# Will this change to a Trainium2 kernel pass its check?

The kernel runs 3 model parts in a row (sana, mpt1b, qwenmoe) on the 8 cores of one Trainium2 chip. It is written with Tile and Bass and kept as a source tree under src/, which a build step joins into one file. The check builds it, runs it in the instruction-level simulator with the race detector on, and compares the outputs with a reference. The source before the change passes.

## The change

~~~diff
--- a/src/mpt1b/order.py
+++ b/src/mpt1b/order.py
@@ -14,11 +14,13 @@
     def mixed(t):
         X[t] = [scores.turned(e, c, m, t, h, S[t][h]) for h in range(2)]
         here[t] = mix.mixed(e, c, m, t, X[t])
+    M[0] = columns.merged(e, c, m, 0, x[0])
     for t in range(3):
-        M[t] = columns.merged(e, c, m, t, x[t])
         QK[t] = qkv.queries_keys(e, c, m, t, x[t], k.gw_qkv, M[t], [lambda: scored(t - 1)] if t else [])
         if t:
             load(2 * t - 2), load(2 * t - 1)
+        if t < 2:
+            M[t + 1] = columns.merged(e, c, m, t + 1, x[t + 1])
         qkv.values(e, m, t, M[t], [lambda: mixed(t - 1)] if t else [])
     scored(2)
     def residual(t, *calls):
@@ -26,30 +28,30 @@
         C[t] = columns.centred(e, m, 3 + t, m.x2[:, t, :], y)
     send = lambda t: x2.__setitem__(t, columns.send(e, c, m, 3 + t, m.x2T[t], C[t]))
     residual(0)
+    k.gw_up = prepare.fold(e, m, "up", [Gm])
+    send(0)
     mixed(2)
-    residual(1, lambda: send(0))
-    k.gw_up = prepare.fold(e, m, "up", [Gm])
-    send(1)
-    residual(2)
+    residual(1)
+    residual(2, lambda: send(1))
     k.y0.finish()
     return x2, send
 def mlp_tiles(k, x2, send):
     e, c, m, q, gw = k.e, k.c, k.m, k.q, k.gw_up
     for i in range(4, 8):
         prepare.load_down(e, m, k.ins, i, [])
-    k.H = []
+    k.H, k.keys = [], []
     def hidden(t, *calls):
         e.nc.scalar.preload_act_table_set(k.ROOTS)
         k.H.append(up.hidden(e, c, m, t, x2[t], gw, columns.merged(e, c, m, 3 + t, x2[t]), calls))
-    send(2)
-    hidden(0)
+    hidden(0, lambda: send(2))
     qprep.load_query(e, q, k.ins, [])
     for i in range(4):
         qprep.load_keys(e, q, k.ins, i, [])
     qprep.load_weights(e, q, k.ins, [])
     hidden(1)
-    part = down.parts(e, m, 0, up.turned(e, c, m, 0, k.H[0]))
-    hidden(2)
+    keys = lambda *parts: [k.keys.append(qprep.turn_keys(e, c, q, i)) for i in parts]
+    part = down.parts(e, m, 0, up.turned(e, c, m, 0, k.H[0]), [[], [lambda: keys(0, 1)], [lambda: keys(2, 3)], [lambda: keys(4, 5)]])
+    hidden(2, lambda: keys(6, 7))
     k.read = [e.pe.at()]
     return down.summed(e, c, m, 0, part)
 def home(k, t, y):
--- a/src/qwenmoe/order.py
+++ b/src/qwenmoe/order.py
@@ -1,10 +1,7 @@
-from src.qwenmoe import mix, prepare, rope, scores, soften, tokens
+from src.qwenmoe import mix, rope, scores, soften, tokens
 class Steps:
     def __init__(self, k, x):
-        self.k, self.x, self.turned = k, x, []
-    def keys(self):
-        for _ in range(4):
-            self.turned.append(prepare.turn_keys(self.k.e, self.k.c, self.k.q, len(self.turned)))
+        self.k, self.x = k, x
     def project(self):
         e, c, q, k = self.k.e, self.k.c, self.k.q, self.k
         ready, root = tokens.scaled(e, c, q, k.more, self.x, k.read)
@@ -12,7 +9,7 @@
     def query(self):
         self.qT = rope.query(self.k.e, self.k.c, self.k.q)
     def score(self):
-        self.st = scores.scores(self.k.e, self.k.q, self.turned[6:], self.qT)
+        self.st = scores.scores(self.k.e, self.k.q, self.k.keys[6:], self.qT)
     def soften(self):
         e, c, q = self.k.e, self.k.c, self.k.q
         self.p, self.diag = soften.softened(e, q, [scores.turned_scores(e, c, q, self.st), q.own])
--- a/src/schedule.py
+++ b/src/schedule.py
@@ -49,7 +49,7 @@
         qprep.load_out(e, q, self.ins, [])
         e.nc.scalar.preload_act_table_set(self.ROOTS)
         s, h = qwenmoe.Steps(self, self.tokens), up.turned(e, c, m, 1, self.H[1])
-        here = down.parts(e, m, 1, h, [[], [s.project], [s.keys, s.keys], [s.query, s.score]])
+        here = down.parts(e, m, 1, h, [[], [s.project], [], [s.query, s.score]])
         h = up.turned(e, c, m, 2, self.H[2])
         self.part = down.parts(e, m, 2, h, [[s.soften], [s.weigh], [s.mix, lambda: mpt1b.last(self, 1, here)], []])
         self.y2.send(q.y2_all[:], q.y2[:], [oproj.output(e, c, q, s.here)])
~~~

## Review

The diff moves the turn_keys calls from qwenmoe Steps.keys into mlp_tiles, and it also moves columns.merged, columns.send and prepare.fold. This first look follows the name turn_keys from the diff: where are turn_keys, down.parts, columns.merged, columns.send, and fold defined, and which lines call turn_keys and down.parts?

~~~text
$ grep -rnE 'turn_keys|def parts|def merged|def send|def fold|def hidden|def centred|def turned|down\.parts|\.keys\b' src
src/mpt1b/down.py:4:def parts(e, m, t, ready, between=((),) * 4):
src/mpt1b/order.py:41:    def hidden(t, *calls):
src/mpt1b/order.py:51:    part = down.parts(e, m, 0, up.turned(e, c, m, 0, k.H[0]))
src/mpt1b/columns.py:5:def centred(e, m, i, x, ready):
src/mpt1b/columns.py:8:def send(e, c, m, i, dst, mark):
src/mpt1b/columns.py:18:def merged(e, c, m, i, arrived):
src/mpt1b/up.py:7:def hidden(e, c, m, t, arrived, gw, marks, meanwhile=()):
src/mpt1b/up.py:24:def turned(e, c, m, t, ready):
src/mpt1b/scores.py:18:def turned(e, c, m, t, h, ready):
src/mpt1b/prepare.py:51:def fold(e, m, which, ready):
src/mpt1b/qkv.py:29:def turned(e, c, m, t, ready):
src/qwenmoe/order.py:7:            self.turned.append(prepare.turn_keys(self.k.e, self.k.c, self.k.q, len(self.turned)))
src/qwenmoe/plan.py:7:        self.keys = a.place("qkeys", "W", 0, [P, PAIRS, 2, P], BF, 4, 6)
src/qwenmoe/scores.py:12:                last = pe.matmul(st[:, j, h, b:b + 1], q.keys[:, 2 * b + h, j, :], q.qT[:, h, b:b + 1], start=True, stop=True)
src/qwenmoe/scores.py:17:def turned_scores(e, c, q, ready):
src/qwenmoe/prepare.py:9:    e.stream.put(f"q_keys{k}", [cache(q.keys[:, 8 * k:8 * k + 8], I["qwenmoe_k_past"][4 * k:4 * k + 4, :, :, :])], after)
src/qwenmoe/prepare.py:21:def turn_keys(e, c, q, part):
src/qwenmoe/prepare.py:24:    blocks = q.keys[:].rearrange("p i j e -> p (i j) e")[:, 8 * part:8 * part + 8, :]
src/sana/inputs.py:18:def turned(e, c, p, gains, t, ready):
src/sana/up.py:8:def fold_up(e, p, ready):
src/sana/up.py:19:def merged(e, c, p, t, arrived):
src/sana/up.py:22:def hidden(e, c, p, t, arrived, gw, marks, soon=()):
src/sana/up.py:36:def send_hidden(e, c, p, t, ready):
src/sana/oproj.py:22:def send_residual(e, c, p, t, centred):
src/schedule.py:52:        here = down.parts(e, m, 1, h, [[], [s.project], [s.keys, s.keys], [s.query, s.score]])
src/schedule.py:54:        self.part = down.parts(e, m, 2, h, [[s.soften], [s.weigh], [s.mix, lambda: mpt1b.last(self, 1, here)], []])
src/common/outputs.py:13:    def send(self, src, ready):
src/common/outputs.py:32:    def send(self, dst, src, ready):
src/common/exchange.py:13:    def send(self, name, parts, slot, ready):
~~~

The grep gave the definitions, but of the calls only those of turn_keys and down.parts: turn_keys is at src/qwenmoe/prepare.py:21, down.parts at src/mpt1b/down.py:4, merged and send in src/mpt1b/columns.py, fold at src/mpt1b/prepare.py:51. This look, following turn_keys, reads src/qwenmoe/prepare.py: which banks, engines and waits does turn_keys use, what does it wait for from the stream, and what does it write?

~~~text
$ cat -n src/qwenmoe/prepare.py | sed -n '1,60p'
1	from src.common.consts import P
2	from src.common.ticks import wait
3	from src.qwenmoe.config import B, COLS
4	def rows_of(dst, w):
5	    return (dst, w[:, :].rearrange("(k p) n -> p k n", p=P))
6	def cache(dst, x):
7	    return (dst.rearrange("p i j e -> p i (j e)"), x.rearrange("b h (p j) e -> p (b h) (j e)", j=2))
8	def load_keys(e, q, I, k, after):
9	    e.stream.put(f"q_keys{k}", [cache(q.keys[:, 8 * k:8 * k + 8], I["qwenmoe_k_past"][4 * k:4 * k + 4, :, :, :])], after)
10	def load_query(e, q, I, after):
11	    e.stream.put("q_q", [rows_of(q.w_q[:], I["qwenmoe_w_q"])], after)
12	    e.stream.put("q_b", [(q.b3[:, COLS * i:COLS * i + COLS], I[f"qwenmoe_b_{n}"][:].unsqueeze(0).to_broadcast((B, COLS))) for i, n in enumerate("qkv")]
13	                 + [(q.cs[:, i, :], I[f"qwenmoe_{n}"][:, :].to_broadcast((B, 64))) for i, n in enumerate(("cos", "sin"))])
14	def load_out(e, q, I, after):
15	    e.stream.put("q_o", [rows_of(q.w_o[:], I["qwenmoe_w_o"])], after)
16	def load_weights(e, q, I, after):
17	    for i, n in enumerate("kv"):
18	        e.stream.put(f"q_{n}", [rows_of(q.w_kv[:, :, i, :], I[f"qwenmoe_w_{n}"])], after)
19	def load_values(e, q, I, after):
20	    e.stream.put("q_vals", [cache(q.vals[:], I["qwenmoe_v_past"][:, :, :, :])], after)
21	def turn_keys(e, c, q, part):
22	    nc, pe = e.nc, e.nc.tensor
23	    e.stream.wait(pe, f"q_keys{part // 2}")
24	    blocks = q.keys[:].rearrange("p i j e -> p (i j) e")[:, 8 * part:8 * part + 8, :]
25	    bank = e.turns.take(pe)
26	    for i in range(8):
27	        last = pe.transpose(bank.bf16[:, P * i:P * i + P], blocks[:, i, :], c.ident[:])
28	    eng, tick, copy = (nc.scalar, e.act, nc.scalar.copy) if part % 2 else (nc.vector, e.dve, nc.vector.tensor_copy)
29	    wait(eng, (e.pe, e.pe.mark(last)))
30	    k = tick.mark(copy(blocks.rearrange("p i e -> p (i e)"), bank.bf16))
31	    bank.free = ((tick, k),)
32	    return tick, k
~~~

The read answered: turn_keys waits on the q_keys stream, takes a bank from e.turns on the tensor engine, transposes eight blocks, and copies them back in place on scalar for odd parts and vector for even parts. This look follows down.parts from the diff: when does it run the callbacks in between, and which banks are live around them?

~~~text
$ cat -n src/mpt1b/down.py | sed -n '1,50p'
1	from src.common.consts import ALU
2	from src.common.ticks import wait
3	from src.mpt1b.config import COLS, HT
4	def parts(e, m, t, ready, between=((),) * 4):
5	    nc, pe = e.nc, e.nc.tensor
6	    e.stream.wait(pe, *m.down_loads)
7	    part, marks = m.part[t % 2], []
8	    wait(pe, ready)
9	    slot = e.exchange.slot()
10	    for n in range(4):
11	        for call in between[n]:
12	            call()
13	        bank = e.acc.take(pe)
14	        for k in range(HT):
15	            last = pe.matmul(bank.f32, m.hidT[t % 2][:, k, :], m.w_down[:, k, 512 * n:512 * n + 512], start=k == 0, stop=k == HT - 1)
16	        mark = e.pe.mark(last)
17	        eng, tick, copy = (nc.scalar, e.act, nc.scalar.copy) if n % 2 else (nc.vector, e.dve, nc.vector.tensor_copy)
18	        wait(eng, (e.pe, mark), m.part_free[t % 2])
19	        k = tick.mark(copy(part[:, 512 * n:512 * n + 512], bank.f32))
20	        bank.free = ((tick, k),)
21	        marks.append((tick, k))
22	    m.hidT_free[t % 2] = (e.pe, mark)
23	    here = e.exchange.send(f"part{t}", [(m.got[t][:], part[:], "rearrange", "R p (S n) -> S p R n")], slot, marks[2:])
24	    m.part_free[t % 2] = e.exchange.sent[slot].at()
25	    return here
26	def summed(e, c, m, t, arrived):
27	    nc, pe, v = e.nc, e.nc.tensor, e.nc.vector
28	    wait(pe, arrived)
29	    bank = e.acc.take(pe)
30	    out = bank.f32[:, 0:COLS]
31	    for r in range(8):
32	        last = pe.matmul(out, c.ident[:], m.got[t][:, r, :], start=r == 0, stop=r == 7)
33	    wait(v, (e.pe, e.pe.mark(last)))
34	    k = e.dve.mark(v.tensor_tensor(out=m.y1[:, t, :], in0=out, in1=m.x2[:, t, :], op=ALU.add))
35	    bank.free = ((e.dve, k),)
36	    return e.dve, k
~~~

The lines of src/qwenmoe/prepare.py showed that turn_keys takes its bank from e.turns and stores a tick in bank.free. This look follows the name turns: where is e.turns built, of how many banks and which, what does its take do with the free mark, and which other lines take banks from it or from its neighbours?

~~~text
$ grep -rnE 'turns|\.take\(|\.free\b|class .*Bank|bank\(' src
src/mpt1b/down.py:13:        bank = e.acc.take(pe)
src/mpt1b/down.py:20:        bank.free = ((tick, k),)
src/mpt1b/down.py:29:    bank = e.acc.take(pe)
src/mpt1b/down.py:35:    bank.free = ((e.dve, k),)
src/mpt1b/mix.py:4:    bank = e.acc.take(pe)
src/mpt1b/mix.py:15:    bank.free = ((e.act, k),)
src/mpt1b/columns.py:15:    bank.free = ((e.act, k),)
src/mpt1b/up.py:14:        bank = e.acc.take(pe)
src/mpt1b/up.py:22:        bank.free = ((e.act, k),)
src/mpt1b/up.py:31:    bank.free = ((e.dve, k),)
src/mpt1b/scores.py:9:    bank = e.side.take(nc.tensor)
src/mpt1b/scores.py:15:    bank.free = ((e.dve, k),)
src/mpt1b/scores.py:25:    bank.free = ((tick, k),)
src/mpt1b/prepare.py:58:        bank = e.side.take(nc.tensor)
src/mpt1b/prepare.py:63:        bank.free = ((e.dve, k),)
src/mpt1b/qkv.py:10:    bank = e.acc.take(pe)
src/mpt1b/qkv.py:18:    bank.free = ((e.act, k),)
src/mpt1b/qkv.py:22:    bank = e.acc.take(pe)
src/mpt1b/qkv.py:27:    bank.free = ((e.dve, k),)
src/mpt1b/qkv.py:36:    bank.free = ((e.dve, k),)
src/mpt1b/oproj.py:9:    bank = e.acc.take(nc.tensor)
src/mpt1b/oproj.py:14:    bank.free = ((e.dve, k),)
src/qwenmoe/tokens.py:11:    bank.free = ((e.dve, k),)
src/qwenmoe/tokens.py:21:    bank = e.side.take(nc.tensor)
src/qwenmoe/tokens.py:28:    bank.free = ((e.act, a),)
src/qwenmoe/tokens.py:36:    qk, val = e.acc.take(pe), e.acc.take(pe)
src/qwenmoe/tokens.py:44:    qk.free, val.free = ((e.dve, a),), ((e.dve, b),)
src/qwenmoe/mix.py:6:    bank = e.side.take(pe)
src/qwenmoe/mix.py:18:    bank.free = ((e.dve, k),)
src/qwenmoe/rope.py:29:    bank.free = ((e.dve, a),)
src/qwenmoe/soften.py:23:    bank.free = ((e.dve, k),)
src/qwenmoe/scores.py:7:    bank = e.side.take(pe)
src/qwenmoe/scores.py:15:    bank.free = ((e.dve, k),)
src/qwenmoe/scores.py:19:    bank = e.side.take(pe)
src/qwenmoe/scores.py:27:    bank.free = ((e.dve, k),)
src/qwenmoe/prepare.py:25:    bank = e.turns.take(pe)
src/qwenmoe/prepare.py:31:    bank.free = ((tick, k),)
src/qwenmoe/oproj.py:8:    bank = e.acc.take(pe)
src/qwenmoe/oproj.py:16:    bank.free = ((e.dve, k),)
src/sana/down.py:9:    bank = e.acc.take(nc.tensor)
(72 lines in all)
~~~

The lines showed that parts runs between[n] before it takes the acc bank for n, after the tensor engine's wait on ready, and the grep (cut at 40 lines) did not show where e.turns is built. The diff passes callbacks to up.hidden: at which point does src/mpt1b/up.py run them, and which bank is live then?

~~~text
$ cat -n src/mpt1b/up.py | sed -n '1,50p'
1	from src.common.consts import ACT
2	from src.common.project import project
3	from src.common.ticks import wait
4	from src.common.turn import turn
5	from src.mpt1b.columns import rows
6	from src.mpt1b.config import HT, ROWS, TILES
7	def hidden(e, c, m, t, arrived, gw, marks, meanwhile=()):
8	    nc, pe, s, r = e.nc, e.nc.tensor, e.nc.scalar, []
9	    i = TILES + t
10	    e.stream.wait(pe, *m.up_loads)
11	    wait(pe, arrived)
12	    for half in range(2):
13	        lo = 512 * half
14	        bank = e.acc.take(pe)
15	        def closing():
16	            wait(pe, gw, r[0])
17	            return [(m.rows[i][:], m.gw_up[:, lo:lo + 512])]
18	        last = project(pe, bank.f32, lambda k: m.x2T[t][:, k, :], lambda k: m.w_up[:, k, lo:lo + 512], ROWS, closing,
19	                       meanwhile if half else [lambda: r.append(rows(e, c, m, i, marks))])
20	        wait(s, (e.pe, e.pe.mark(last)), marks[1], m.hid_free[t % 2])
21	        k = e.act.mark(s.activation(out=m.hid[t % 2][:, lo:lo + 512], in_=bank.f32, func=ACT.Gelu_apprx_tanh, scale=m.tmp[i][:, 3:4]))
22	        bank.free = ((e.act, k),)
23	    return e.act, k
24	def turned(e, c, m, t, ready):
25	    hid = m.hid[t % 2]
26	    bank, mark = turn(e, c, [(hid[:, 128 * j:128 * j + 128], 128) for j in range(HT)], [ready])
27	    m.hid_free[t % 2] = mark
28	    v = e.nc.vector
29	    wait(v, mark, m.hidT_free[t % 2])
30	    k = e.dve.mark(v.tensor_copy(m.hidT[t % 2][:].rearrange("p j t -> p (j t)"), bank.bf16))
31	    bank.free = ((e.dve, k),)
32	    return e.dve, k
~~~

The diff interleaves residual, send, fold and merged in a new order, and the grep put columns.centred, send and merged in src/mpt1b/columns.py. This look reads that file: which buffers, slots and banks do centred, send and merged use, and do they depend on the order in which they are called?

~~~text
$ cat -n src/mpt1b/columns.py | sed -n '1,50p'
1	from src.common.norm import centre, merge, turn_rows
2	from src.common.ticks import wait
3	from src.common.turn import turn
4	from src.mpt1b.config import EPS_COL, TILES
5	def centred(e, m, i, x, ready):
6	    wait(e.nc.vector, ready, m.xc_free[i % 2])
7	    return centre(e, x, m.stat[i], m.xc[i % 2][:], m.own[:, i // TILES, :])
8	def send(e, c, m, i, dst, mark):
9	    nc, xc = e.nc, m.xc[i % 2]
10	    bank, turned = turn(e, c, [(xc[:, 0:128], 128), (xc[:, 128:256], 128)], [(e.dve, mark)])
11	    m.xc_free[i % 2] = turned
12	    slot = e.exchange.slot(nc.scalar)
13	    wait(nc.scalar, turned)
14	    k = e.act.mark(nc.scalar.copy(m.mine[slot][:], bank.bf16[:, 0:256].rearrange("p (j t) -> p j t", j=2)))
15	    bank.free = ((e.act, k),)
16	    return e.exchange.send(f"m{i}", [(m.stats[i][:], m.stat[i][:], "repeat", "R p s -> S p R s"),
17	                                     (dst[:], m.mine[slot][:], "repeat", "R p j t -> S p (R j) t")], slot, [(e.act, k), (e.dve, mark)])
18	def merged(e, c, m, i, arrived):
19	    wait(e.nc.vector, arrived, m.md_free[i % TILES])
20	    return merge(e, m.stats[i][:], c.eps[:, EPS_COL:EPS_COL + 1], m.tmp[i], m.md[i % TILES][:], m.tmp[i][:, 3:4], False)
21	def rows(e, c, m, i, marks):
22	    mark = turn_rows(e, c, m.md[i % TILES][:], m.rows[i][:], marks[:1])
23	    m.md_free[i % TILES] = mark
24	    return mark
~~~

The diff reorders the calls of src/mpt1b/order.py and the grep showed the old call at line 51 there. This look reads the whole order: what stands before and after the hunks, and when are the q_keys loads placed?

~~~text
$ cat -n src/mpt1b/order.py | sed -n '1,72p'
1	from src.mpt1b import columns, down, mix, oproj, prepare, qkv, scores, up
2	from src.qwenmoe import prepare as qprep
3	def attention(k, x):
4	    e, c, m = k.e, k.c, k.m
5	    Gm = prepare.make_G(e, m, k.more, "mpt1b_g_m", [m.G_read])
6	    for i in range(8, 16, 2):
7	        prepare.load_up(e, m, k.ins, i, i + 2, [e.pe.at()])
8	    prepare.load_out(e, m, k.ins, [])
9	    load = lambda i: prepare.load_down(e, m, k.ins, i, [*k.free_sana, e.pe.at()])
10	    QK, T, S, X, here, M, C, x2 = {}, {}, {}, {}, {}, {}, {}, {}
11	    def scored(t):
12	        T[t] = qkv.turned(e, c, m, t, QK[t])
13	        S[t] = [scores.scores(e, m, t, h, [T[t], k.alibi]) for h in range(2)]
14	    def mixed(t):
15	        X[t] = [scores.turned(e, c, m, t, h, S[t][h]) for h in range(2)]
16	        here[t] = mix.mixed(e, c, m, t, X[t])
17	    for t in range(3):
18	        M[t] = columns.merged(e, c, m, t, x[t])
19	        QK[t] = qkv.queries_keys(e, c, m, t, x[t], k.gw_qkv, M[t], [lambda: scored(t - 1)] if t else [])
20	        if t:
21	            load(2 * t - 2), load(2 * t - 1)
22	        qkv.values(e, m, t, M[t], [lambda: mixed(t - 1)] if t else [])
23	    scored(2)
24	    def residual(t, *calls):
25	        y = oproj.residual(e, m, t, k.p.y0[:, t + 1, 0:256], here[t], calls)
26	        C[t] = columns.centred(e, m, 3 + t, m.x2[:, t, :], y)
27	    send = lambda t: x2.__setitem__(t, columns.send(e, c, m, 3 + t, m.x2T[t], C[t]))
28	    residual(0)
29	    mixed(2)
30	    residual(1, lambda: send(0))
31	    k.gw_up = prepare.fold(e, m, "up", [Gm])
32	    send(1)
33	    residual(2)
34	    k.y0.finish()
35	    return x2, send
36	def mlp_tiles(k, x2, send):
37	    e, c, m, q, gw = k.e, k.c, k.m, k.q, k.gw_up
38	    for i in range(4, 8):
39	        prepare.load_down(e, m, k.ins, i, [])
40	    k.H = []
41	    def hidden(t, *calls):
42	        e.nc.scalar.preload_act_table_set(k.ROOTS)
43	        k.H.append(up.hidden(e, c, m, t, x2[t], gw, columns.merged(e, c, m, 3 + t, x2[t]), calls))
44	    send(2)
45	    hidden(0)
46	    qprep.load_query(e, q, k.ins, [])
47	    for i in range(4):
48	        qprep.load_keys(e, q, k.ins, i, [])
49	    qprep.load_weights(e, q, k.ins, [])
50	    hidden(1)
51	    part = down.parts(e, m, 0, up.turned(e, c, m, 0, k.H[0]))
52	    hidden(2)
53	    k.read = [e.pe.at()]
54	    return down.summed(e, c, m, 0, part)
55	def home(k, t, y):
56	    k.y1[t // 2].send(k.m.y1_all[t][:], k.m.y1[:, t, :], [y])
57	def last(k, t, here):
58	    home(k, t, down.summed(k.e, k.c, k.m, t, here))
~~~

The lines answered: in up.hidden the callbacks run in the second project, under a live acc bank; in columns.py, xc_free and exchange slots follow call order. Hazards: shared banks, exchange slots or counts in the new order, DVE blocking in early merged or fold, lost waits on keys. The take calls likely lead to src/common/banks.py: how are acc, side and turns formed, and what does take wait for?

~~~text
$ cat -n src/common/banks.py | sed -n '1,60p'
1	from src.common.consts import BF, F32
2	from src.common.ticks import wait
3	class Bank:
4	    def __init__(self, nc, es, i):
5	        self.t = es.enter_context(nc.psum_tensor(f"bank{i}", [128, 512], F32))
6	        self.free = ()
7	    @property
8	    def f32(self):
9	        return self.t[:]
10	    @property
11	    def bf16(self):
12	        return self.t[:].bitcast(BF)
13	class Ring:
14	    def __init__(self, banks):
15	        self.banks, self.i = list(banks), 0
16	    def take(self, pe):
17	        bank = self.banks[self.i % len(self.banks)]
18	        self.i += 1
19	        wait(pe, *bank.free)
20	        return bank
~~~

The lines answered half: take at src/common/banks.py:16-20 waits on the bank's last free mark and then hands it out, so a live bank is safe where its ring does not wrap inside one user; the ring sizes were not shown there. The diff moves send(0), send(1), send(2), and each goes through e.exchange at src/common/exchange.py:13: how do slots, send semaphores, and arrival counts depend on the order?

~~~text
$ cat -n src/common/exchange.py | sed -n '1,60p'
1	from src.common.ticks import Tick, wait
2	class Exchange:
3	    def __init__(self, tc, slots=4):
4	        self.tc, self.g = tc, tc.nc.gpsimd
5	        self.sent = [Tick(tc, f"sent{i}") for i in range(slots)]
6	        self.turn = 0
7	    def slot(self, *engines):
8	        i = self.turn % len(self.sent)
9	        self.turn += 1
10	        for eng in engines:
11	            wait(eng, self.sent[i].at())
12	        return i
13	    def send(self, name, parts, slot, ready):
14	        arrive = Tick(self.tc, f"arrive_{name}", fresh=True)
15	        wait(self.g, *ready)
16	        for dst, src, how, pattern in parts:
17	            op = self.g.remote_dma_broadcast_einops(dst, src, remote_sem=arrive.sem, local_sem=self.sent[slot].sem, **{how: pattern})
18	            arrive.n += op.ins.remote_sem_inc()
19	            self.sent[slot].n += self.g.remote_dma_broadcast_local_sem_inc
20	        return arrive.at()
21	    def finish(self):
22	        for tick in self.sent:
23	            wait(self.g, tick.at())
~~~

The lines answered: src/common/exchange.py:7-12 hands out four slots round robin and waits only on engines passed in; 14 makes a fresh arrival tick per name, so arrival counts cannot mix. The diff swaps send(0) with mixed(2), so their slots swap: who takes slots and waits on sent, which rings hold which banks, and where is gw_up placed?

~~~text
$ grep -rnE 'exchange\.(slot|sent|send)|\.sent\b|Ring\(|gw_up|G_read|mixed?_free|mine\b|xT_free' src
src/mpt1b/down.py:9:    slot = e.exchange.slot()
src/mpt1b/down.py:23:    here = e.exchange.send(f"part{t}", [(m.got[t][:], part[:], "rearrange", "R p (S n) -> S p R n")], slot, marks[2:])
src/mpt1b/down.py:24:    m.part_free[t % 2] = e.exchange.sent[slot].at()
src/mpt1b/mix.py:12:    slot = e.exchange.slot(nc.scalar)
src/mpt1b/mix.py:14:    k = e.act.mark(nc.scalar.copy(m.mine[slot][:], bank.f32[:, 0:256].rearrange("p (h t) -> p h t", h=2)))
src/mpt1b/mix.py:16:    return e.exchange.send(f"mmix{t}", [(m.mixT[t][:], m.mine[slot][:], "repeat", "R p j t -> S p (R j) t")], slot, [(e.act, k)])
src/mpt1b/order.py:5:    Gm = prepare.make_G(e, m, k.more, "mpt1b_g_m", [m.G_read])
src/mpt1b/order.py:31:    k.gw_up = prepare.fold(e, m, "up", [Gm])
src/mpt1b/order.py:37:    e, c, m, q, gw = k.e, k.c, k.m, k.q, k.gw_up
src/mpt1b/plan.py:6:    def __init__(self, e, small, mine):
src/mpt1b/plan.py:7:        a, self.mine = e.arena, mine
src/mpt1b/plan.py:46:        self.gw_up = s.put("mgw_up", [P, HIDDEN], BF, 3, 5)
src/mpt1b/columns.py:12:    slot = e.exchange.slot(nc.scalar)
src/mpt1b/columns.py:14:    k = e.act.mark(nc.scalar.copy(m.mine[slot][:], bank.bf16[:, 0:256].rearrange("p (j t) -> p j t", j=2)))
src/mpt1b/columns.py:16:    return e.exchange.send(f"m{i}", [(m.stats[i][:], m.stat[i][:], "repeat", "R p s -> S p R s"),
src/mpt1b/columns.py:17:                                     (dst[:], m.mine[slot][:], "repeat", "R p j t -> S p (R j) t")], slot, [(e.act, k), (e.dve, mark)])
src/mpt1b/up.py:17:            return [(m.rows[i][:], m.gw_up[:, lo:lo + 512])]
src/mpt1b/prepare.py:53:    w, gw, n, names = (m.w_qkv, m.gw_qkv, 3 * COLS, ("m_q", "m_k", "m_v")) if which == "qkv" else (m.w_up, m.gw_up, HIDDEN, m.up_loads)
src/mpt1b/prepare.py:64:    m.G_read = e.pe, last
src/qwenmoe/tokens.py:10:    k = e.dve.mark(v.tensor_copy(q.mine[:], src[:, :, :, 1]))
src/qwenmoe/tokens.py:12:    slot = e.exchange.slot()
src/qwenmoe/tokens.py:13:    return e.exchange.send("qx", [(q.xT[:], q.mine[:], "repeat", "R p j b -> S p (R j) b")], slot, [(e.dve, k)])
src/qwenmoe/mix.py:19:    return e.exchange.send("qmix", [(q.mixT[:], q.mix[:], "repeat", "R p j b -> S p (R j) b")], e.exchange.slot(), [(e.dve, k)])
src/qwenmoe/plan.py:17:        self.mine = s.put("qmine", [P, 2, B], BF, 4, 6)
src/qwenmoe/oproj.py:13:        last = pe.matmul(out[:, P * j:P * j + P], q.mine[:, j, :], c.ident[:], start=False, stop=j == 1, skip_group_check=True)
src/sana/mix.py:10:    slot = e.exchange.slot(s)
src/sana/mix.py:11:    mine, rest, dst = p.mine[slot], p.rest[slot], p.xt[t]
src/sana/mix.py:13:    s.copy(mine[:], bank.f32[:, 0:256].rearrange("p (j t) -> p j t", j=2))
src/sana/mix.py:16:    return e.exchange.send(f"mix{t}", [(dst[:, 0:16, :], mine[:], "repeat", "R p j t -> S p (R j) t"),
src/sana/order.py:59:    k.free_sana = [e.pe.at(), e.act.at(), e.dve.at(), *(s.at() for s in e.exchange.sent)]
src/sana/plan.py:40:        self.mine = [small.put(f"mine{i}", [P, 2, P], BF, 1, 3 if i else 4) for i in range(4)]
src/sana/columns.py:6:    slot = e.exchange.slot(engine)
src/sana/columns.py:9:    copy(p.mine[slot][:], bank.bf16[:, 0:256].rearrange("p (j t) -> p j t", j=2))
src/sana/columns.py:14:    return [(dst[:, 0:16, :], p.mine[slot][:], "repeat", "R p j t -> S p (R j) t"),
src/sana/up.py:40:    return e.exchange.send(f"hid{t}", spread(p, slot, p.xt[t]), slot, [m])
src/sana/oproj.py:27:    return e.exchange.send(f"x2{t}", [stats, *spread(p, slot, p.xt[4 + t])], slot, [m, (e.dve, centred)])
src/schedule.py:29:        self.m, self.q = MptPlan(e, self.shelf, p.mine), QwenPlan(e)
src/common/outputs.py:12:        self.sent, self.arrive = Tick(e.tc, f"{name}_sent"), Tick(e.tc, f"{name}_here", fresh=True)
src/common/outputs.py:20:                g.remote_dma(self.buf[r - 1, :, :], src, self.arrive.sem, self.sent.sem, peer.peer_pid, peer.peer_routing_id, few(peer.peer_dma_mask))
src/common/outputs.py:23:                g.sem_inc(self.sent.sem, ENGINES)
(61 lines in all)
~~~

The lines answered in part: slots in src/mpt1b/mix.py:12 and columns.py:12 are waited for on scalar, mine comes from src/sana/plan.py:40 with lifetimes 1 to 3 (slot 0 to 4), and gw_up is put at src/mpt1b/plan.py:46 with 3 to 5; rings were cut off. The diff moves fold ahead of send(0) and mixed(2): which shelf bytes can gw_up inherit from tiles that those calls still use?

~~~text
$ cat -n src/mpt1b/plan.py | sed -n '1,70p'
1	from src.common.arena import Shelf
2	from src.common.consts import BF, F32, P
3	from src.mpt1b.config import COLS, D, HIDDEN, HT, KT, T, TILES
4	LAST = (3, 3, 3, 4, 4, 5)
5	class Plan:
6	    def __init__(self, e, small, mine):
7	        a, self.mine = e.arena, mine
8	        self.w_qkv = a.place("mw_qkv", "M", 0, [P, KT, 3 * COLS], BF, 0, 3)
9	        self.w_o = a.place("mw_o", "M", 24576, [P, KT, COLS], BF, 0, 3)
10	        self.w_up = a.place("mw_up", "D", 20736, [P, KT, HIDDEN], BF, 1, 5)
11	        self.w_down = a.place("mw_down", "E", 0, [P, HT, D], BF, 3, 6)
12	        self.xT = [a.place(f"mxT{t}", "XT", 4608 * (5 + t), [P, KT, P], BF, 3, 3) for t in range(TILES)]
13	        self.x2T = [a.place(f"mx2T{t}", "XT", 4608 * (5 + t), [P, KT, P], BF, 4, 4 + t // 2) for t in range(TILES)]
14	        self.mixT = [a.place(f"mmixT{t}", "XT", 4608 * (1 + t), [P, KT, P], BF, 3, 3 + t // 2) for t in range(TILES)]
15	        self.got = [a.place(f"mgot{t}", "XT", 4608 * (1 + t), [P, 8, COLS], BF, 4 + t // 2, 5 + t) for t in range(TILES)]
16	        self.y1_all = [a.place(f"y1_all{t}", "XT", 4608 * i, [P, 8, COLS], BF, 5 + t, 6 + t // 2) for t, i in enumerate((5, 1, 7))]
17	        self.part = [a.place(f"mpart{i}", "XT", 4608 * 4 * i, [P, D], BF, 4, 6) for i in range(2)]
18	        s, end = Shelf(a, "D", 8192), Shelf(a, "D", 53504)
19	        self.qkN = [s.put(f"mqkN{i}", [P, 2 * COLS], BF, 3, 3) for i in range(2)]
20	        self.vN = s.put("mvN", [P, TILES, COLS], BF, 3, 3)
21	        self.qkT = s.put("mqkT", [P, 4, T], BF, 3, 3)
22	        self.s = [s.put(f"ms{h}", [P, T], F32, 3, 3) for h in range(2)]
23	        self.p = [s.put(f"mp{h}", [P, T], BF, 3, 3) for h in range(2)]
24	        self.bias = end.put("mbias", [P, 2, T], F32, 1, 3)
25	        self.pT = [x.put(f"mpT{h}", [P, T], BF, 3, 3) for h, x in enumerate((s, end))]
26	        self.gap, self.hide = (a.place(f"m{n}", "D", 8192 + at, [P, w], F32, 1, 1) for n, at, w in (("gap", 0, T), ("hide", 1536, P)))
27	        s = Shelf(a, "D", 8192)
28	        self.hid = [s.put(f"mhid{i}", [P, HIDDEN], BF, 4, 6) for i in range(2)]
29	        self.hidT = [s.put(f"mhidT{i}", [P, HT, P], BF, 4, 6) for i in range(2)]
30	        s = small
31	        self.x2 = s.put("mx2", [P, TILES, COLS], F32, 3, 7)
32	        self.y1 = s.put("my1", [P, TILES, COLS], BF, 5, 7)
33	        self.xc = [s.put(f"mxc{i}", [P, COLS], BF, 2, 3 + i) for i in range(2)]
34	        self.own = s.put("mown", [P, 2, COLS], BF, 0, 4)
35	        self.slope_bf = s.put("mslope_bf", [P, 2], BF, 0, 2)
36	        self.slope = s.put("mslope", [P, 4], F32, 0, 2)
37	        self.stat = [s.put(f"mstat{i}", [P, 8], F32, 2, 3 + i // 5) for i in range(2 * TILES)]
38	        self.stats = [s.put(f"mstats{i}", [P, 8, 8], F32, 2, LAST[i]) for i in range(2 * TILES)]
39	        self.tmp = [s.put(f"mtmp{i}", [P, 8], F32, 2, LAST[i]) for i in range(2 * TILES)]
40	        self.red = [s.put(f"mred{h}", [P, 8], F32, 3, 3) for h in range(2)]
41	        self.md = [s.put(f"mmd{i}", [P, P], BF, 0, 4 + i // 2) for i in range(TILES)]
42	        self.rows = [s.put(f"mrows{i}", [P, P], BF, 2, LAST[i]) for i in range(2 * TILES)]
43	        self.G = s.put("mG", [P, 17, 32], BF, 0, 3)
44	        s = Shelf(a, "W", 24576)
45	        self.gw_qkv = s.put("mgw_qkv", [P, 3 * COLS], BF, 3, 3)
46	        self.gw_up = s.put("mgw_up", [P, HIDDEN], BF, 3, 5)
~~~

The lines answered: no tile put on small in src/mpt1b/plan.py starts in phase 4; gw_up at plan.py:46 lies on the W shelf beside gw_qkv, apart from the XT and D tiles of mixed(2). Following turns, side and ready: which banks form each ring, what does the qwenmoe scores wait for, and how does fold write gw_up?

~~~text
$ grep -rnE 'Ring\(|\bturns\b|\.side\b|wait\(pe, .*(ready|keys|turned|qT)|out=gw|gw\[|\.at\(\)\]|def (put|wait|mark|at|take)\b' src
src/mpt1b/down.py:8:    wait(pe, ready)
src/mpt1b/mix.py:6:        wait(pe, ready[h])
src/mpt1b/order.py:7:        prepare.load_up(e, m, k.ins, i, i + 2, [e.pe.at()])
src/mpt1b/order.py:9:    load = lambda i: prepare.load_down(e, m, k.ins, i, [*k.free_sana, e.pe.at()])
src/mpt1b/order.py:53:    k.read = [e.pe.at()]
src/mpt1b/scores.py:9:    bank = e.side.take(nc.tensor)
src/mpt1b/prepare.py:58:        bank = e.side.take(nc.tensor)
src/mpt1b/prepare.py:62:        k = e.dve.mark(nc.vector.tensor_copy(gw[:, lo:hi], out))
src/qwenmoe/tokens.py:21:    bank = e.side.take(nc.tensor)
src/qwenmoe/tokens.py:34:    wait(pe, ready)
src/qwenmoe/mix.py:6:    bank = e.side.take(pe)
src/qwenmoe/scores.py:6:    wait(pe, *keys, qT)
src/qwenmoe/scores.py:7:    bank = e.side.take(pe)
src/qwenmoe/scores.py:19:    bank = e.side.take(pe)
src/qwenmoe/scores.py:20:    wait(pe, ready)
src/qwenmoe/prepare.py:23:    e.stream.wait(pe, f"q_keys{part // 2}")
src/qwenmoe/prepare.py:25:    bank = e.turns.take(pe)
src/sana/mix.py:6:    wait(pe, *ready)
src/sana/mix.py:7:    bank = e.side.take(pe)
src/sana/inputs.py:20:    wait(pe, (e.dve, ready))
src/sana/order.py:29:    k.phase0 = [e.pe.at()]
src/sana/state.py:7:    bank, total = e.side.take(pe), e.side.take(pe)
src/sana/state.py:9:    wait(pe, *ready)
src/sana/up.py:12:    bank = e.side.take(nc.tensor)
src/sana/up.py:16:    m = e.dve.mark(nc.vector.tensor_copy(p.gw[:], out))
src/sana/up.py:29:        return [(p.rows[t][:], p.gw[:])]
src/common/turn.py:3:    bank = e.turns.take(e.nc.tensor)
src/common/norm.py:28:    bank = e.turns.take(nc.tensor)
src/common/arena.py:35:    def put(self, name, shape, dtype, first, last):
src/common/gains.py:20:        main, rest = e.turns.take(pe), e.side.take(pe)
src/common/banks.py:16:    def take(self, pe):
src/common/stream.py:18:    def put(self, name, pairs, after=(), queue="sp", piece=512):
src/common/stream.py:26:    def wait(self, engine, *names):
src/common/env.py:12:        self.acc = Ring(banks[0:4])
src/common/env.py:13:        self.turns = Ring(banks[4:6])
src/common/env.py:14:        self.side = Ring(banks[6:8])
src/common/env.py:15:        self.wide = Ring(banks[4:8])
src/common/ticks.py:4:    def mark(self, inst, by=1):
src/common/ticks.py:8:    def at(self, n=None):
src/common/ticks.py:10:def wait(engine, *marks):
~~~

The lines answered: src/common/env.py:12-14 gives acc banks 0-3, turns 4-5, side 6-7; qwenmoe/scores.py:6 waits on the tensor engine for the keys marks and qT; mpt1b/prepare.py:62 writes gw on vector under a mark. Left open: the body of src/common/stream.py, norm.py's merge, and the rest of fold. The question now: does the changed kernel pass?

## Verdict

1. The change issues merged(t+1) before values(t), fold before send(0) and mixed(2), send(1) inside residual(2), send(2) inside hidden(0), and turns the keys in parts(0) and hidden(2).
2. Banks: env.py:12-14 separates acc, turns and side; banks.py:16-20 waits on the last free mark. Transposes under a live acc bank therefore use other banks.
3. Keys: prepare.py:23 still waits for each load, and the loads are put before hidden(1). Parts 0 to 7 keep their order; copies alternate vector and scalar, so keys[6:] holds the last mark of each, and scores.py:6 waits for both.
4. Exchange: send(0) and mixed(2) swap slots. Both wait on scalar for the old send (columns.py:12, mix.py:12); arrival ticks are fresh per name (exchange.py:14). send(2) keeps its slot.
5. Memory: send(0) still precedes centred for tile 2, which reuses xc[1] and waits xc_free. md[0..2] are separate, with md_free waited (columns.py:19). gw_up lies on the W shelf, for phases 3 to 5 (plan.py:46), and hidden waits for gw (up.py:16).
6. Order: x2[t] is set before hidden(t) reads it, and each local wait names an earlier mark.
7. Open: the bodies of stream.wait, merge and fold were not read. The early fold weighs most; a fault there is unlikely, since its result carries a mark.

Forecast: passes.

## The check

~~~text
tile_stack_sana_mpt1b_qwenmoe.py: 49 modules, 1526 lines
Relative error of output 0 in the simulator: 2.710e-03
Relative error of output 1 in the simulator: 4.012e-03
Relative error of output 2 in the simulator: 4.808e-03
1 passed
~~~

## What the pass rests on

The verdict's run answered: the changed kernel passes with output errors of 2.7e-3 to 4.8e-3. In it, turn_keys takes the two turns banks in close succession, guarded by the free mark at src/qwenmoe/prepare.py:31. This look follows the wait call there to src/common/ticks.py: does wait or mark order more than the named tick, so that a missing free mark would be hidden?

~~~text
$ cat -n src/common/ticks.py | sed -n '1,40p'
1	class Tick:
2	    def __init__(self, tc, name, fresh=False):
3	        self.sem, self.n = tc.alloc_semaphore(name, fresh=fresh), 0
4	    def mark(self, inst, by=1):
5	        inst.then_inc(self.sem, by)
6	        self.n += by
7	        return self.n
8	    def at(self, n=None):
9	        return self, self.n if n is None else n
10	def wait(engine, *marks):
11	    for tick, n in marks:
12	        if n:
13	            engine.wait_ge(tick.sem, n)
~~~

The lines answered: src/common/ticks.py:10-13 makes each wait for a nonzero count a plain wait_ge on the named tick, and mark only increments, so wait and mark themselves add no further order. The turns ring has two banks, so part 2 takes the bank of part 0. This patch drops the free mark of turn_keys: does the race detector find the reuse?

The free mark at src/qwenmoe/prepare.py:31 makes the next taker of a turns bank wait until the scalar or vector copy has read the turned keys. The change packs keys(0, 1), keys(2, 3), keys(4, 5) and keys(6, 7) into parts(0) and hidden(2), and env.py:13 gives turns two banks. Without the mark, take waits on an older mark, so the transposes of part 2 can write the bank of part 0 while its vector copy reads it. The acc wait in between names an older scalar mark. That should be a data race.

~~~diff
--- a/src/qwenmoe/prepare.py
+++ b/src/qwenmoe/prepare.py
@@ -28,6 +28,5 @@
     eng, tick, copy = (nc.scalar, e.act, nc.scalar.copy) if part % 2 else (nc.vector, e.dve, nc.vector.tensor_copy)
     wait(eng, (e.pe, e.pe.mark(last)))
     k = tick.mark(copy(blocks.rearrange("p i e -> p (i e)"), bank.bf16))
-    bank.free = ((tick, k),)
     return tick, k
 
~~~

data race: the race detector likely reports a RaceCondition on PSUM bank 4 or 5, between a transpose on the tensor engine and the copy of an earlier keys part on vector or scalar.

~~~text
tile_stack_sana_mpt1b_qwenmoe.py: 49 modules, 1525 lines
E   concourse.bass_interp.WorkerRaceCondition: Worker process crashed during simulation: 2 (exit code 1), 3 (exit code 1), 4 (exit code 1), 6 (exit code 1), 7 (exit code 1)
E   Worker 2 raised bass_rust.PsumBankConflict: PSUM bank conflict (core 1): PE WRITE(bank5) and the earlier DVE READ(bank5) both use PSUM bank 5, partitions 0-31, and nothing orders them: the earlier instruction is DVE instruction #250 and engine PE is only synchronized with DVE instructions through #248. Two engines may not access one 2048-byte PSUM bank within the same 32-partition quadrant at the same time, reads included and whether or not their bytes overlap (here partitions 0-127 on DVE and 0-127 on PE): the bank is one single-ported RAM per partition and the hardware does not arbitrate. On trn2 the NEFF runs to completion and NRT reports TRAINIUM_NC_ERROR_TYPE_PSUM_COLLISION (NRT_EXEC_COMPLETED_WITH_ERR, code 1004), a colliding read can return corrupted data and a colliding Activation or DVE write is mostly dropped; measured for every pairing of a PE write, an Activation read or write and a DVE read or write in one block, clean across quadrants and across banks. Order the two with a semaphore wait, or put them on different banks. (neuron-cc's scheduler fences such pairs, in a
E   Prior Instruction I-2954 : DVE TensorCopy wait:S[t_pe]>=113 out=[dt.bfloat16@timed_kernel/qkeys_272_set:[[8192, 128], [1, 1024]]] in=[dt.bfloat16@bank5_set:[[1024, 128], [1, 1024]]]  update:S[t_dve]++1 layer=timed_kernel
E   Current Instruction I-2980 :  PE Matmult wait:S[t_dve]>=189 out=[dt.bfloat16@bank5_set:[[1024, 128], [1, 128]]] in=[dt.bfloat16@timed_kernel/ident_98_set:[[128, 128], [1, 128]], dt.bfloat16@timed_kernel/qkeys_272_set+2048:[[8192, 128], [1, 128]]] start_tensor_calc=True stop_tensor_calc=True is_transpose=True tile_size=(128, 128) tile_position=(0, 0)  layer=timed_kernel
E   Prior READ AP: PhysicalAccessPattern(ap=[[1024, 128], [1, 1024]], offset=0, dtype=dt.bfloat16, dynamic_ap_info=None, memref='bank5', memsetref='bank5_set', shape_register=None, bass_ap=None)
E   Current WRITE AP: PhysicalAccessPattern(ap=[[1024, 128], [1, 128]], offset=0, dtype=dt.bfloat16, dynamic_ap_info=None, memref='bank5', memsetref='bank5_set', shape_register=None, bass_ap=None)
E   Prior Instruction Traceback:
E     File "test_sim_stack_sana_mpt1b_qwenmoe.py", line 1161, in test_tile_stack_sana_mpt1b_qwenmoe
E       _rtest()
E     File "test_sim_stack_sana_mpt1b_qwenmoe.py", line 867, in test_tile_stack_sana_mpt1b_qwenmoe
E       _ret = tile_stack_sana_mpt1b_qwenmoe_kernel(tc, ins, outs)
E     File "src/main.py:11, in tile_stack_sana_mpt1b_qwenmoe_kernel
E       schedule__run(tc, ins, outs)
E     File "src/schedule.py:90, in schedule__run
E       schedule__section(tc, k, "second", k.second)
E     File "src/schedule.py:74, in schedule__section
E       body()
E     File "src/schedule.py:43, in second
E       y = mpt1b_order__mlp_tiles(self, *self.x2)
E     File "src/mpt1b/order.py:53, in mpt1b_order__mlp_tiles
E       part = mpt1b_down__parts(e, m, 0, mpt1b_up__turned(e, c, m, 0, k.H[0]), [[], [lambda: keys(0, 1)], [lambda: keys(2, 3)], [lambda: keys(4, 5)]])
E     File "src/mpt1b/down.py:12, in mpt1b_down__parts
E       call()
E     File "src/mpt1b/order.py:53, in <lambda>
E       part = mpt1b_down__parts(e, m, 0, mpt1b_up__turned(e, c, m, 0, k.H[0]), [[], [lambda: keys(0, 1)], [lambda: keys(2, 3)], [lambda: keys(4, 5)]])
E     File "src/mpt1b/order.py:52, in <lambda>
E       keys = lambda *parts: [k.keys.append(qwenmoe_prepare__turn_keys(e, c, q, i)) for i in parts]
E     File "src/qwenmoe/prepare.py:30, in qwenmoe_prepare__turn_keys
E       k = tick.mark(copy(blocks.rearrange("p i e -> p (i e)"), bank.bf16))
E   Current Instruction Traceback:
E     File "test_sim_stack_sana_mpt1b_qwenmoe.py", line 1161, in test_tile_stack_sana_mpt1b_qwenmoe
E       _rtest()
E     File "test_sim_stack_sana_mpt1b_qwenmoe.py", line 867, in test_tile_stack_sana_mpt1b_qwenmoe
E       _ret = tile_stack_sana_mpt1b_qwenmoe_kernel(tc, ins, outs)
E     File "src/main.py:11, in tile_stack_sana_mpt1b_qwenmoe_kernel
E       schedule__run(tc, ins, outs)
E     File "src/schedule.py:90, in schedule__run
E       schedule__section(tc, k, "second", k.second)
E     File "src/schedule.py:74, in schedule__section
E       body()
...
E       keys = lambda *parts: [k.keys.append(qwenmoe_prepare__turn_keys(e, c, q, i)) for i in parts]
E     File "src/qwenmoe/prepare.py:27, in qwenmoe_prepare__turn_keys
E       last = pe.transpose(bank.bf16[:, common_consts__P * i:common_consts__P * i + common_consts__P], blocks[:, i, :], c.ident[:])
E   (The other workers' errors are in this exception's `raised`, and on stderr.)
1 failed
~~~

## Why

In src/qwenmoe/prepare.py, turn_keys transposes on PE into a bank of the turns ring, banks 4 and 5 (src/common/env.py:13), and a vector or scalar copy reads it. Line 31 stores that copy's mark as the bank's free mark, and take in src/common/banks.py waits for it before handing the bank out again. The run without line 31 failed as forecast, with a WorkerRaceCondition: worker 2's PsumBankConflict sets part 2's transpose against part 0's DVE copy, unordered, on bank 5. This bears out the mark alone; the runs do not isolate the earlier merged and fold, the moved sends or the wait on keys[6:].

To carry away: in these runs, successive key transposes through a two-bank ring held with each copy's mark stored as the bank's free mark, and failed when it was dropped.

Read before the verdict: src/qwenmoe/prepare.py:1-60, src/mpt1b/down.py:1-50, src/mpt1b/up.py:1-50, src/mpt1b/columns.py:1-50, src/mpt1b/order.py:1-72, src/common/banks.py:1-60, src/common/exchange.py:1-60, src/mpt1b/plan.py:1-70.
